# Will this change to a Trainium2 kernel pass its check?

The kernel runs 4 model parts in a row (deberta, fastc, griffin, zamba) on the 8 cores of one Trainium2 chip. It is written with Tile and Bass and kept as a source tree under src/, which a build step joins into one file. The check builds it, runs it in the instruction-level simulator with the race detector on, and compares the outputs with a reference. The source before the change passes.

## The change

~~~diff
--- a/src/schedule.py
+++ b/src/schedule.py
@@ -125,16 +125,16 @@
         za_enter.run(g)
         for h, y in enumerate((r.y0, r.y1)):
             x.gather(h, y[:], "R p q d -> S p q R d")
-    tables.fetch(g, ACT.Exp)
     za_mix.run(g)
     za_close.residual(g)
     sp.dma_start(out=g.outs[2][:, :], in_=g.y_all[2][:, :, :].rearrange("t r d -> t (r d)"))
     flat = lambda t: t[:]
     with Exchange(g.tc, [z.all_sums2[:], z.outs0[:], z.outs1[:]]) as x:
-        za_close.squares(g)
-        x.gather(0, z.sums2[:], "R p q -> S p R q")
         for q, out in enumerate((z.out0, z.out1)):
             za_close.project(g, q)
+            if q == 0:
+                za_close.squares(g)
+                x.gather(0, z.sums2[:], "R p q -> S p R q")
             x.scatter(1 + q, out[:], "R p S c -> S p R c")
     za_close.root(g)
     y3 = [g.y_all[3][q * 128 : (q + 1) * 128, :, :] for q in range(2)]
--- a/src/zamba/close.py
+++ b/src/zamba/close.py
@@ -22,22 +22,23 @@
     nc, z = g.nc, g.zamba
     summed, moved, kept = g.sem.pe[0], g.sem.act[0], g.sem.dve[0]
     out, banks = ((z.out0, (0, 1, 2, 3)), (z.out1, (5, 6, 7, 4)))[q]
-    w = [stream.slot(g, W_O + i) for i in range(2)]
+    w, mg = [stream.slot(g, W_O + i) for i in range(2)], (z.mg0, z.mg1, z.mg2, z.mg3)
     done = {
-        (summed, 4): [z.mg[:], *(s[:] for s in w)],
+        (summed, 4): [*(t[:] for t in mg), *(s[:] for s in w)],
         (moved, 2): [out[:], *g.arena.held(banks[0], banks[2])],
         (kept, 2): [out[:], *g.arena.held(banks[1], banks[3])],
     }
     with g.tc.tile_critical(name=f"za_out{q}", done=done):
+        for h in range(HEADS):
+            for n in range(4):
+                at = h % 2 * D + n * 512
+                last = nc.tensor.matmul(g.arena.bank(banks[n]), lhsT=mg[h][:, q * 128 : (q + 1) * 128], rhs=w[h // 2][:, at : at + 512], start=h == 0, stop=h == HEADS - 1)
+                if h == HEADS - 1:
+                    last.then_inc(summed, 1)
         for n in range(4):
-            bank = g.arena.bank(banks[n])
-            for h in range(HEADS):
-                at = h % 2 * D + n * 512
-                last = nc.tensor.matmul(bank, lhsT=z.mg[:, h, q * 128 : (q + 1) * 128], rhs=w[h // 2][:, at : at + 512], start=h == 0, stop=h == HEADS - 1)
-            last.then_inc(summed, 1)
             engine, copy, sem = (nc.vector, nc.vector.tensor_copy, kept) if n % 2 else (nc.scalar, nc.scalar.copy, moved)
             engine.wait_ge(summed, n + 1)
-            copy(out[:, 2 * n : 2 * n + 2, :], bank.rearrange("p (s c) -> p s c", s=2)).then_inc(sem, 1)
+            copy(out[:, 2 * n : 2 * n + 2, :], g.arena.bank(banks[n]).rearrange("p (s c) -> p s c", s=2)).then_inc(sem, 1)
 def root(g):
     z = g.zamba
     added, rooted = g.sem.dve[0], g.sem.pool[0]
--- a/src/zamba/enter.py
+++ b/src/zamba/enter.py
@@ -1,5 +1,6 @@
 from concourse import mybir
 from src.common import clock, stream
+from src.zamba import links
 from src.zamba.config import BLOCKS, EPS, GET, HEADS, IN, K, PUT, T, TAPS
 from src.zamba.plan import U_COLS, W_U, W_Z
 ACT, ALU, AXIS = mybir.ActivationFunctionType, mybir.AluOpType, mybir.AxisListType
@@ -25,28 +26,34 @@
     pool.tensor_tensor(root, root, g.c.root[:].to_broadcast([128, 2]), ALU.pow).then_inc(rooted, 1)
 def run(g):
     nc, z, arena = g.nc, g.zamba, g.arena
-    made, swept, spread, timed = g.sem.pe[:4]
-    curved, softened = g.sem.act[:2]
-    added, scaled, stepped = g.sem.dve[:3]
+    made, swept, spreads, timed, linked, turned = g.sem.pe[:6]
+    curved, softened, faded = g.sem.act[:3]
+    added, scaled, stepped, masked, gapped, valued = g.sem.dve[:6]
     rooted = g.sem.pool[0]
     slots = [stream.slot(g, n) for n in (W_U, W_U + 1, W_Z, W_Z + 1)]
     done = {
         (made, 1 + BLOCKS + HEADS): [z.h[:], z.w_dt[:], *(s[:] for s in slots)],
         (swept, BLOCKS): [z.raw[:], z.taps[:]],
-        (spread, 1): [z.ones[:], g.c.ones[:]],
-        (curved, BLOCKS + 1): [z.u[:], z.gate[:], *arena.held(4, 5)],
+        (spreads, 3): [z.ones[:], g.c.ones[:], z.sel[:], z.dt[:]],
+        (curved, BLOCKS + 1): [z.u[:], z.gate[:]],
         (softened, 1): [z.rate[:]],
-        (added, 5): [z.all_sums[:], z.root[:], z.diag[:], g.c.eye32[:], *arena.held(6)],
+        (added, 5): [z.all_sums[:], z.root[:], z.diag[:]],
         (rooted, 1): [g.c.root[:]],
-        (scaled, 1 + BLOCKS + HEADS): [z.scale[:], z.gate[:], *arena.held(0, 2)],
+        (scaled, 1 + BLOCKS + HEADS): [z.scale[:], z.gate[:], *arena.held(0)],
         (timed, 1): [g.c.eye32[:]],
-        (stepped, 3): [z.step[:], z.one[:], z.dt[:], z.by[:], *arena.held(7)],
+        (stepped, 3): [z.step[:], z.one[:]],
+        (linked, 1): [],
+        (masked, 3): [z.link[:], z.tri[:], *arena.held(2)],
+        (gapped, 2 * HEADS): arena.held(6, 7),
+        (faded, HEADS): [z.fade[:]],
+        (turned, HEADS): [g.c.eye[:]],
+        (valued, 2 * HEADS): [z.v[:], z.by[:], *arena.held(4, 5)],
     }
     with g.tc.tile_critical(name="za_in", done=done):
         clock.keep(g, 7, 8)
         for n in range(4):
             make(g, n, slots, made, scaled)
-        scales(g, added, rooted, spread)
+        scales(g, added, rooted, spreads)
         take(g, 0, made, scaled)
         nc.scalar.wait_ge(scaled, 1)
         nc.scalar.activation(z.dt[:, 0, :], z.dt[:, 0, :], ACT.Softplus, bias=z.rate[:, 0:1]).then_inc(softened, 1)
@@ -58,6 +65,15 @@
                 make(g, n + 3, slots, made, scaled)
             if n == 3:
                 steps(g, softened, stepped, timed)
+            if n == 4:
+                links.links(g, curved, linked, masked)
+            if n == 5:
+                links.spread(g, stepped, spreads)
+            if 5 <= n < 5 + HEADS:
+                links.gaps(g, n - 5, spreads, gapped)
+            if n > BLOCKS:
+                links.values(g, n - 1 - BLOCKS, curved, turned, valued)
+                links.fade(g, n - 1 - BLOCKS, gapped, faded)
         nc.scalar.wait_ge(scaled, 1 + BLOCKS + HEADS)
         nc.scalar.activation(z.gate[:], z.gate[:], ACT.Silu).then_inc(curved, 1)
 def bank_of(g, n):
@@ -90,7 +106,7 @@
         out = z.gate[:, n - 1 - BLOCKS, :]
     dve.wait_ge(made, n + 1)
     dve.tensor_tensor(out, bank_of(g, n), scale, ALU.mult).then_inc(scaled, 1)
-def scales(g, added, rooted, spread):
+def scales(g, added, rooted, spreads):
     nc, z, bank = g.nc, g.zamba, g.arena.bank(6)[:, 0:T]
     root_of(g, z.all_sums[:], z.root[:], IN, EPS, added, rooted)
     nc.vector.wait_ge(rooted, 1)
@@ -99,8 +115,8 @@
     nc.tensor.wait_ge(added, 4)
     for q in range(2):
         last = nc.tensor.matmul(bank[:, q * 128 : (q + 1) * 128], lhsT=z.ones[:], rhs=z.diag[:, q, :], start=True, stop=True)
-    last.then_inc(spread, 1)
-    nc.vector.wait_ge(spread, 1)
+    last.then_inc(spreads, 1)
+    nc.vector.wait_ge(spreads, 1)
     nc.vector.tensor_copy(z.scale[:], bank).then_inc(added, 1)
     nc.vector.wait_ge(added, 5)
 def sweep(g, n, swept, scaled, curved):
--- /dev/null
+++ b/src/zamba/links.py
@@ -0,0 +1,45 @@
+from concourse import mybir
+from src.common.arena import BF16
+from src.zamba.config import GET, HEADS, PUT, T
+ACT, ALU = mybir.ActivationFunctionType, mybir.AluOpType
+def links(g, curved, linked, masked):
+    nc, z = g.nc, g.zamba
+    bank = g.arena.bank(3)[:, 0 : T + 128]
+    put, get = z.u[:, PUT, :], z.u[:, GET, :]
+    nc.tensor.wait_ge(curved, 2)
+    nc.tensor.matmul(bank[:, 0:T], lhsT=put[:, 0:128], rhs=get, start=True, stop=True)
+    nc.tensor.matmul(bank[:, T:], lhsT=put[:, 128:], rhs=get[:, 128:], start=True, stop=True).then_inc(linked, 1)
+    nc.vector.wait_ge(linked, 1)
+    for cols in (slice(0, 128), slice(T, T + 128)):
+        nc.vector.tensor_tensor(z.link[:, cols], bank[:, cols], z.tri[:], ALU.mult).then_inc(masked, 1)
+    nc.vector.tensor_copy(z.link[:, 128:T], bank[:, 128:T]).then_inc(masked, 1)
+def spread(g, stepped, spreads):
+    pe, z = g.nc.tensor, g.zamba
+    pe.wait_ge(stepped, 3)
+    for h in range(HEADS):
+        last = pe.matmul(g.arena.bank(6 + h // 2)[:, h % 2 * T : h % 2 * T + T], lhsT=z.sel[:, h, :], rhs=z.dt[:, 1, :], start=True, stop=True)
+        if h % 2:
+            last.then_inc(spreads, 1)
+def gaps(g, h, spreads, gapped):
+    dve, z = g.nc.vector, g.zamba
+    bank = g.arena.bank(6 + h // 2)[:, h % 2 * T : h % 2 * T + T]
+    dve.wait_ge(spreads, 2 + h // 2)
+    for q, (src, to) in enumerate(((bank, slice(0, T)), (bank[:, 128:], slice(T, T + 128)))):
+        dve.tensor_scalar(z.fade[:, h, to], src, z.by[:, 1, q, h : h + 1], 0.0, ALU.subtract, ALU.min).then_inc(gapped, 1)
+def fade(g, h, gapped, faded):
+    act, z = g.nc.scalar, g.zamba
+    act.wait_ge(gapped, 2 * h + 2)
+    act.activation(z.fade[:, h, :], z.fade[:, h, :], ACT.Exp).then_inc(faded, 1)
+def values(g, h, curved, turned, valued):
+    nc, z = g.nc, g.zamba
+    bank = g.arena.bank(4 + h % 2, BF16)[:, 0:T].rearrange("p (q e) -> p q e", q=2)
+    nc.tensor.wait_ge(curved, HEADS + 2)
+    if h >= 2:
+        nc.tensor.wait_ge(valued, 2 * (h - 1))
+    for q in range(2):
+        last = nc.tensor.transpose(bank[:, q, :], z.u[:, h, q * 128 : (q + 1) * 128], g.c.eye[:])
+    last.then_inc(turned, 1)
+    nc.vector.wait_ge(turned, h + 1)
+    for q in range(2):
+        nc.vector.tensor_scalar(z.v[:, h, q, :], bank[:, q, :], z.by[:, 0, q, h : h + 1], None, ALU.mult).then_inc(valued, 1)
+
--- a/src/zamba/mix.py
+++ b/src/zamba/mix.py
@@ -1,106 +1,54 @@
 from concourse import mybir
-from src.common.arena import BF16
-from src.zamba.config import GET, HEADS, PUT, T
+from src.zamba.config import HEADS, T
 from src.zamba.plan import G_O
 ACT, ALU = mybir.ActivationFunctionType, mybir.AluOpType
 def run(g):
-    nc, z, arena = g.nc, g.zamba, g.arena
-    linked, spread, turned, mixed = g.sem.pe[:4]
-    faded, squared, gained = g.sem.act[:3]
-    masked, gapped, weighed, valued, skipped = g.sem.dve[:5]
+    z, arena = g.zamba, g.arena
+    mixed = g.sem.pe[0]
+    squared, gained = g.sem.act[:2]
+    weighed, skipped = g.sem.dve[:2]
     gated = g.sem.pool[0]
     done = {
-        (linked, 1): [],
-        (masked, 3): [z.tri[:], *arena.held(3)],
-        (spread, HEADS): [z.sel[:], z.dt[:]],
-        (gapped, 2 * HEADS): arena.held(4, 5),
-        (faded, HEADS): [],
         (weighed, HEADS): [z.fade[:], z.link[:]],
-        (turned, HEADS): [z.u[:], g.c.eye[:]],
-        (valued, 2 * HEADS): [z.by[:], *arena.held(6)],
         (mixed, HEADS): [z.v[:], z.w[:]],
-        (skipped, HEADS): [z.u[:], z.skip[:], *arena.held(0)],
+        (skipped, HEADS): [z.u[:], z.skip[:], *arena.held(6, 7)],
         (gated, HEADS): [z.gate[:]],
         (squared, HEADS): [z.sq2[:]],
-        (gained, HEADS): [z.m[:], z.mg[:], z.cols[:]],
+        (gained, 1): [z.mg0[:]],
+        (gained, 2): [z.mg1[:]],
+        (gained, 3): [z.mg2[:]],
+        (gained, HEADS): [z.mg3[:], z.m[:], z.cols[:]],
     }
     with g.tc.tile_critical(name="za_mix", done=done):
-        gaps(g, 0, spread, weighed, gapped)
-        links(g, linked, masked)
-        for s in range(HEADS + 2):
+        for s in range(HEADS + 1):
             if s < HEADS:
-                if s:
-                    gaps(g, s, spread, weighed, gapped)
-                fade(g, s, gapped, faded)
-                values(g, s, turned, mixed, valued)
-            if 1 <= s <= HEADS:
-                weigh(g, s - 1, faded, masked, mixed, weighed)
-                mix(g, s - 1, weighed, valued, skipped, mixed)
-            if s >= 2:
-                finish(g, s - 2, mixed, skipped, gated, squared, gained)
-def links(g, linked, masked):
-    nc, z = g.nc, g.zamba
-    bank = g.arena.bank(3)[:, 0 : T + 128]
-    put, get = z.u[:, PUT, :], z.u[:, GET, :]
-    nc.tensor.matmul(bank[:, 0:T], lhsT=put[:, 0:128], rhs=get, start=True, stop=True)
-    nc.tensor.matmul(bank[:, T:], lhsT=put[:, 128:], rhs=get[:, 128:], start=True, stop=True).then_inc(linked, 1)
-    nc.vector.wait_ge(linked, 1)
-    for cols in (slice(0, 128), slice(T, T + 128)):
-        nc.vector.tensor_tensor(z.link[:, cols], bank[:, cols], z.tri[:], ALU.mult).then_inc(masked, 1)
-    nc.vector.tensor_copy(z.link[:, 128:T], bank[:, 128:T]).then_inc(masked, 1)
-def gaps(g, h, spread, weighed, gapped):
-    nc, z = g.nc, g.zamba
-    bank = g.arena.bank(4 + h % 2)[:, 0:T]
-    if h >= 2:
-        nc.tensor.wait_ge(gapped, 2 * (h - 1))
-    nc.tensor.matmul(bank, lhsT=z.sel[:, h, :], rhs=z.dt[:, 1, :], start=True, stop=True).then_inc(spread, 1)
-    nc.vector.wait_ge(spread, h + 1)
-    if h >= 2:
-        nc.vector.wait_ge(weighed, h - 1)
-    for q, (src, to) in enumerate(((bank, slice(0, T)), (bank[:, 128:], slice(T, T + 128)))):
-        nc.vector.tensor_scalar(z.fade[:, h % 2, to], src, z.by[:, 1, q, h : h + 1], 0.0, ALU.subtract, ALU.min).then_inc(gapped, 1)
-def fade(g, h, gapped, faded):
-    act, z = g.nc.scalar, g.zamba
-    act.wait_ge(gapped, 2 * h + 2)
-    act.activation(z.fade[:, h % 2, :], z.fade[:, h % 2, :], ACT.Exp).then_inc(faded, 1)
-def values(g, h, turned, mixed, valued):
-    nc, z = g.nc, g.zamba
-    bank = g.arena.bank(6, BF16)[:, 0:T].rearrange("p (q e) -> p q e", q=2)
-    if h:
-        nc.tensor.wait_ge(valued, 2 * h)
-    for q in range(2):
-        last = nc.tensor.transpose(bank[:, q, :], z.u[:, h, q * 128 : (q + 1) * 128], g.c.eye[:])
-    last.then_inc(turned, 1)
-    nc.vector.wait_ge(turned, h + 1)
-    if h >= 2:
-        nc.vector.wait_ge(mixed, h - 1)
-    for q in range(2):
-        nc.vector.tensor_scalar(z.v[:, h % 2, q, :], bank[:, q, :], z.by[:, 0, q, h : h + 1], None, ALU.mult).then_inc(valued, 1)
-def weigh(g, h, faded, masked, mixed, weighed):
+                weigh(g, s, mixed, weighed)
+                mix(g, s, weighed, skipped, mixed)
+            if s:
+                finish(g, s - 1, mixed, skipped, gated, squared, gained)
+def weigh(g, h, mixed, weighed):
     dve, z = g.nc.vector, g.zamba
-    dve.wait_ge(faded, h + 1)
-    dve.wait_ge(masked, 3)
     if h >= 2:
         dve.wait_ge(mixed, h - 1)
-    dve.tensor_tensor(z.w[:, h % 2, :], z.fade[:, h % 2, :], z.link[:], ALU.mult).then_inc(weighed, 1)
-def mix(g, h, weighed, valued, skipped, mixed):
+    dve.tensor_tensor(z.w[:, h % 2, :], z.fade[:, h, :], z.link[:], ALU.mult).then_inc(weighed, 1)
+def mix(g, h, weighed, skipped, mixed):
     pe, z = g.nc.tensor, g.zamba
-    bank = g.arena.bank(h % 2)[:, 0:T]
+    bank = g.arena.bank(6 + h % 2)[:, 0:T]
     pe.wait_ge(weighed, h + 1)
-    pe.wait_ge(valued, 2 * h + 2)
     if h >= 2:
         pe.wait_ge(skipped, h - 1)
-    pe.matmul(bank, lhsT=z.v[:, h % 2, 0, :], rhs=z.w[:, h % 2, 0:T], start=True, stop=False)
-    pe.matmul(bank[:, 128:], lhsT=z.v[:, h % 2, 1, :], rhs=z.w[:, h % 2, T:], start=False, stop=True).then_inc(mixed, 1)
+    pe.matmul(bank, lhsT=z.v[:, h, 0, :], rhs=z.w[:, h % 2, 0:T], start=True, stop=False)
+    pe.matmul(bank[:, 128:], lhsT=z.v[:, h, 1, :], rhs=z.w[:, h % 2, T:], start=False, stop=True).then_inc(mixed, 1)
 def finish(g, h, mixed, skipped, gated, squared, gained):
     nc, z, m = g.nc, g.zamba, g.zamba.m[:, h % 2, :]
     nc.vector.wait_ge(mixed, h + 1)
     if h >= 2:
-        nc.vector.wait_ge(gained, h - 1)
-    nc.vector.scalar_tensor_tensor(m, z.u[:, h, :], z.skip[:, h : h + 1], g.arena.bank(h % 2)[:, 0:T], ALU.mult, ALU.add).then_inc(skipped, 1)
+        nc.vector.wait_ge(squared, h - 1)
+    nc.vector.scalar_tensor_tensor(m, z.u[:, h, :], z.skip[:, h : h + 1], g.arena.bank(6 + h % 2)[:, 0:T], ALU.mult, ALU.add).then_inc(skipped, 1)
     nc.gpsimd.wait_ge(skipped, h + 1)
     nc.gpsimd.tensor_tensor(m, m, z.gate[:, h, :], ALU.mult).then_inc(gated, 1)
     nc.scalar.wait_ge(gated, h + 1)
+    out = (z.mg0, z.mg1, z.mg2, z.mg3)[h]
+    nc.scalar.activation(out[:], m, ACT.Copy, scale=z.cols[:, G_O + h : G_O + h + 1]).then_inc(gained, 1)
     nc.scalar.activation(z.sq2[:, h, :], m, ACT.Square).then_inc(squared, 1)
-    nc.scalar.activation(z.mg[:, h, :], m, ACT.Copy, scale=z.cols[:, G_O + h : G_O + h + 1]).then_inc(gained, 1)
 
--- a/src/zamba/plan.py
+++ b/src/zamba/plan.py
@@ -33,12 +33,15 @@
     "step": (5248, [HEADS, T], F32),
     "by": (6272, [P, 2, 2, HEADS], F32),
     "link": (6336, [P, T + 128], F32),
-    "fade": (7872, [P, 2, T + 128], F32),
-    "w": (10944, [P, 2, T + 128], BF16),
-    "v": (12480, [P, 2, 2, P], BF16),
+    "fade": (7872, [P, HEADS, T + 128], F32),
+    "w": (14016, [P, 2, T + 128], BF16),
+    "v": (15552, [P, HEADS, 2, P], BF16),
     "m": (18944, [P, 2, T], F32),
     "sq2": (20992, [P, HEADS, T], BF16),
-    "mg": (23040, [P, HEADS, T], BF16),
+    "mg0": (23040, [P, T], BF16),
+    "mg1": (23552, [P, T], BF16),
+    "mg2": (24064, [P, T], BF16),
+    "mg3": (24576, [P, T], BF16),
     "x": (25088, [P, 2, COLS], BF16),
     "y0": (26112, [P, COLS], BF16),
     "y1": (26624, [P, COLS], BF16),
~~~

## Review

The diff moves zamba tiles inside src/zamba/plan.py: fade grows to HEADS slots at 7872, w goes to 14016, v to 15552, and mg splits into four tiles. Which tiles of src/zamba/plan.py lie at these offsets?

~~~text
$ cat -n src/zamba/plan.py | sed -n '1,80p'
1	import concourse.bass as bass
2	from src.common.arena import BF16, F32, P
3	from src.common.stream import rows
4	from src.zamba.config import BLOCKS, COLS, HEADS, K, T, TAPS, V
5	G_A, G_O, TAP = 0, 16, 20
6	U_COLS = 1024
7	NCOLS = TAP + TAPS * BLOCKS
8	W_Z, W_U, W_O = 25, 27, 29
9	NEXT = 31
10	CONSTS = {
11	    "rows": (0, [64, P], BF16),
12	    "cols": (256, [P, NCOLS], F32),
13	    "skip": (448, [P, HEADS], BF16),
14	    "head": (480, [HEADS, 2], BF16),
15	    "rate": (512, [HEADS, 2], F32),
16	    "raw_dt": (544, [P, 2 * K, HEADS], BF16),
17	    "w_dt": (672, [P, K, HEADS], BF16),
18	    "tri": (736, [P, P], F32),
19	    "ones": (1248, [P, P], F32),
20	    "sel": (1760, [HEADS, HEADS, P], F32),
21	    "one": (3808, [HEADS, T], F32),
22	    "taps": (4832, [P, BLOCKS, TAPS, P], BF16),
23	}
24	END = 10976
25	WORK = {
26	    "scale": (0, [P, T], F32),
27	    "sq": (1024, [P, T], F32),
28	    "sums": (2048, [P, 2], F32),
29	    "all_sums": (2080, [P, 8, 2], F32),
30	    "root": (2144, [P, 2], F32),
31	    "diag": (2176, [P, 2, P], F32),
32	    "dt": (3200, [HEADS, 2, T], F32),
33	    "step": (5248, [HEADS, T], F32),
34	    "by": (6272, [P, 2, 2, HEADS], F32),
35	    "link": (6336, [P, T + 128], F32),
36	    "fade": (7872, [P, 2, T + 128], F32),
37	    "w": (10944, [P, 2, T + 128], BF16),
38	    "v": (12480, [P, 2, 2, P], BF16),
39	    "m": (18944, [P, 2, T], F32),
40	    "sq2": (20992, [P, HEADS, T], BF16),
41	    "mg": (23040, [P, HEADS, T], BF16),
42	    "x": (25088, [P, 2, COLS], BF16),
43	    "y0": (26112, [P, COLS], BF16),
44	    "y1": (26624, [P, COLS], BF16),
45	    "sums2": (27136, [P, 2], F32),
46	    "all_sums2": (27168, [P, 8, 2], F32),
47	    "root2": (27232, [P, 2], F32),
48	    "h": (29184, [P, 8, T], BF16),
49	    "raw": (33280, [P, BLOCKS, 3 + T], BF16),
50	    "u": (36416, [P, BLOCKS, T], BF16),
51	    "gate": (39488, [P, HEADS, T], BF16),
52	    "out0": (43296, [P, 8, COLS], BF16),
53	    "out1": (47392, [P, 8, COLS], BF16),
54	    "outs0": (51488, [P, 8, COLS], BF16),
55	    "outs1": (55584, [P, 8, COLS], BF16),
56	}
57	def loads(ins, pid):
58	    w = lambda n: ins["zamba_w_" + n]
59	    out = {}
60	    for h in range(2):
61	        out[W_Z + h] = [(i * 4 * 512, rows(w("z"), i * K + 4 * h, i * K + 4 * h + 4)) for i in range(2)]
62	        out[W_U + h] = []
63	        for i in range(2):
64	            part = rows(w("u"), i * K + 4 * h, i * K + 4 * h + 4)
65	            first = i * 4 * U_COLS
66	            out[W_U + h] += [(first, part[:, :, bass.ds(pid * 512, 512)], 0, U_COLS), (first + 512, part[:, :, V:], 0, U_COLS)]
67	        out[W_O + h] = [(0, rows(w("o"), 2 * h, 2 * h + 2))]
68	    return out
~~~

The table gives fade 7872, w 10944, v 12480 with nothing listed between 13504 (12480 plus 2*2*128*2, given P 128) and m at 18944; no lifetimes were shown. The first diff hunk is in src/schedule.py: which other tiles are placed beside the zamba work area?

~~~text
$ cat -n src/schedule.py | sed -n '1,80p'
1	from concourse import mybir
2	from src.common import stream, tables
3	from src.common.arena import BF16, WORK, recut
4	from src.common.exchange import Exchange
5	from src.deberta import attend as de_attend, ffn as de_ffn, load as de_load, mix as de_mix, plan as de_plan, project as de_project
6	from src.deberta.config import HALO, OWN, ROWS
7	from src.fastc import attend as fc_attend, close as fc_close, conv as fc_conv, half as fc_half, load as fc_load, plan as fc_plan, project as fc_project
8	from src.griffin import enter as gr_enter, load as gr_load, mlp as gr_mlp, plan as gr_plan, recur as gr_recur, rows as gr_rows
9	from src.griffin.config import CHUNKS, MAIN, TAIL_AT
10	from src.zamba import close as za_close, enter as za_enter, load as za_load, mix as za_mix, plan as za_plan
11	ACT = mybir.ActivationFunctionType
12	def place(g):
13	    g.loads = de_plan.loads(g.ins) | fc_plan.loads(g.ins) | gr_plan.loads(g.ins) | za_plan.loads(g.ins, g.c.pid)
14	    shift = lambda plan, by: {n: (at + by, *rest) for n, (at, *rest) in plan.items()}
15	    fc_at = max(de_plan.END, za_plan.END)
16	    gr_at = fc_at + fc_plan.END
17	    work = gr_at + gr_plan.END
18	    lay = lambda name, consts, at, plan: g.arena.lay(name, shift(consts, at) | shift(plan, work), WORK)
19	    g.deberta = lay("de", de_plan.CONSTS, 0, de_plan.WORK)
20	    g.fastc = lay("fc", fc_plan.CONSTS, fc_at, fc_plan.WORK)
21	    g.griffin = lay("gr", gr_plan.CONSTS, gr_at, gr_plan.WORK)
22	    g.zamba = lay("za", za_plan.CONSTS, 0, za_plan.WORK)
23	    dram = lambda name, shape: g.nc.dram_tensor(name, shape, BF16)
24	    g.y_all = [dram("y0_all", [8, OWN, 768]), dram("y1_all", [8, OWN, 512]), dram("y2_all", [512, 8, 128]), dram("y3_all", [256, 8, 256])]
25	def run(g):
26	    place(g)
27	    de_load.slots(g)
28	    de_load.run(g)
29	    fc_load.clear(g)
30	    gr_load.clear(g)
31	    fc_load.run(g)
32	    gr_load.run(g)
33	    deberta(g)
34	    fastc(g)
35	    griffin(g)
36	    zamba(g)
37	def deberta(g):
38	    d = g.deberta
39	    de_project.run(g)
40	    with Exchange(g.tc, [d.mixr[:]]) as x:
41	        de_attend.run(g)
42	        x.scatter(0, recut(d.mixt[:, 0:ROWS], [d.mixt[:].ap[0], [OWN, 8], [1, ROWS]]), "R p S a -> S p R a")
43	    tables.fetch(g, ACT.Gelu_apprx_tanh)
44	    de_mix.run(g)
45	    stream.feed(g, 5, 11, 1)
46	    fc_load.prepare(g)
47	    de_ffn.run(g)
48	    stream.feed(g, 12, 14)
49	    tables.fetch(g, ACT.Silu)
50	def fastc(g):
51	    d, f = g.deberta, g.fastc
52	    fc_half.run(g, 1)
53	    tables.fetch(g, ACT.Exp)
54	    za_load.run(g)
55	    with Exchange(g.tc, [f.kts[:], f.vs[0:OWN, :, :]]) as x:
56	        fc_project.keys(g)
57	        x.gather(0, f.own[:].rearrange("p k t -> p (k t)"), "R p f -> S p R f")
58	        x.gather(1, f.v[HALO : HALO + OWN, :], "R p f -> S p R f")
59	    fc_project.queries(g)
60	    with Exchange(g.tc, [g.y_all[0][:, :, :]]) as x:
61	        fc_attend.run(g)
62	        x.gather(0, d.y[HALO : HALO + OWN, :], "R p f -> S R p f")
63	    stream.feed(g, 15, 23, 2)
64	    tables.fetch(g, ACT.Sigmoid)
65	    fc_conv.run(g)
66	    stream.feed(g, 24, 25)
67	    fc_half.run(g, 2)
68	    stream.feed(g, 26, 26)
69	def griffin(g):
70	    f, r, sp = g.fastc, g.griffin, g.nc.sync
71	    for t in (r.u, r.tail_u):
72	        g.nc.gpsimd.memset(t[:, 0:3], 0.0)
73	    with Exchange(g.tc, [r.h[:]]) as x:
74	        fc_close.run(g)
75	        gr_enter.scale(g)
76	        x.gather(0, r.own[:].rearrange("p k t -> p (k t)"), "R p f -> S p R f")
77	    gr_load.prepare(g)
78	    tables.fetch(g, ACT.Gelu_apprx_tanh)
79	    lanes = (slice(0, 96), slice(96, 128))
80	    with Exchange(g.tc, [*(r.us[at, :, :] for at in lanes), g.y_all[1][:, :, :]]) as x:
~~~

Lines 12 to 22 put the griffin and zamba work tables on the same base, work, so r.y0 and r.y1, which the context lines of the first hunk gather just before za_mix, share a region with fade, w and v. What stands around those gathers, and are they still in flight while za_enter runs?

~~~text
$ cat -n src/schedule.py | sed -n '80,159p'
80	    with Exchange(g.tc, [*(r.us[at, :, :] for at in lanes), g.y_all[1][:, :, :]]) as x:
81	        gr_enter.run(g)
82	        for i, u in enumerate((r.uc[0:MAIN, :], r.tail_uc[TAIL_AT, :])):
83	            view = r.us[lanes[i], :, :].rearrange_multi_partition("(r q) k t -> r q k t", r=8)
84	            x.gather(i, u.rearrange_multi_partition("(q k) t -> q k t", k=CHUNKS), "R q k t -> S R q k t", view)
85	        x.gather(2, f.y[HALO : HALO + OWN, :], "R p f -> S R p f")
86	    stream.feed(g, 27, 28, 3)
87	    tables.fetch(g, ACT.Exp)
88	    za_load.prepare(g)
89	    za_load.join(g, 25)
90	    za_load.join(g, 26)
91	    gr_rows.residual(g)
92	    with Exchange(g.tc, [r.mixr[at, :, :] for at in lanes]) as x:
93	        gr_recur.run(g)
94	        for i, mix in enumerate((r.mix[0:MAIN, :], r.tail_mix[TAIL_AT, :])):
95	            view = r.mixr[lanes[i], :, :].rearrange_multi_partition("(r q) k a -> r q k a", r=8)
96	            x.scatter(i, mix.rearrange_multi_partition("(q k) (s a) -> q k s a", k=CHUNKS, s=8), "R q k S a -> S R q k a", view)
97	    za_load.join(g, 27)
98	    with Exchange(g.tc, [r.hs2[:], r.xts[:]]) as x:
99	        gr_rows.run(g)
100	        x.gather(0, r.ht[:].rearrange("p k t -> p (k t)"), "R p f -> S p R f")
101	        x.scatter(1, r.xt[:], "R p S a -> S p R a")
102	    tables.fetch(g, ACT.Gelu_apprx_tanh)
103	    za_load.join(g, 28)
104	    with Exchange(g.tc, [r.parts0[:]]) as x:
105	        gr_mlp.run(g, 0)
106	        x.scatter(0, r.part0[:], "R p S t -> S p R t")
107	    stream.feed(g, 29, 30, 4)
108	def zamba(g):
109	    r, z, sp = g.griffin, g.zamba, g.nc.sync
110	    g.nc.gpsimd.memset(z.raw[:, :, 0:3], 0.0)
111	    with Exchange(g.tc, [r.parts1[:], z.h[:], z.all_sums[:]]) as x:
112	        gr_mlp.run(g, 1)
113	        x.scatter(0, r.part1[:], "R p S t -> S p R t")
114	        tables.fetch(g, ACT.Softplus)
115	        gr_mlp.add_up(g, 0)
116	        x.gather(1, r.yt0[:], "R p t -> S p R t")
117	        za_enter.squares(g, r.yt0)
118	        x.gather(2, z.sums[:], "R p q -> S p R q")
119	    gr_mlp.add_up(g, 1)
120	    stream.hold(g, 5)
121	    for i in range(2):
122	        sp.dma_start(out=g.outs[i][:, :], in_=g.y_all[i][:, :, :].rearrange("r p f -> (r p) f"))
123	    y2 = g.y_all[2][:, :, :].rearrange("(h q p) r d -> h p q r d", h=2, p=128)
124	    with Exchange(g.tc, [y2[0], y2[1]]) as x:
125	        za_enter.run(g)
126	        for h, y in enumerate((r.y0, r.y1)):
127	            x.gather(h, y[:], "R p q d -> S p q R d")
128	    tables.fetch(g, ACT.Exp)
129	    za_mix.run(g)
130	    za_close.residual(g)
131	    sp.dma_start(out=g.outs[2][:, :], in_=g.y_all[2][:, :, :].rearrange("t r d -> t (r d)"))
132	    flat = lambda t: t[:]
133	    with Exchange(g.tc, [z.all_sums2[:], z.outs0[:], z.outs1[:]]) as x:
134	        za_close.squares(g)
135	        x.gather(0, z.sums2[:], "R p q -> S p R q")
136	        for q, out in enumerate((z.out0, z.out1)):
137	            za_close.project(g, q)
138	            x.scatter(1 + q, out[:], "R p S c -> S p R c")
139	    za_close.root(g)
140	    y3 = [g.y_all[3][q * 128 : (q + 1) * 128, :, :] for q in range(2)]
141	    with Exchange(g.tc, y3) as x:
142	        for q, y in enumerate((z.y0, z.y1)):
143	            za_close.finish(g, q)
144	            x.gather(q, y[:], "R p c -> S p R c")
145	    for q in range(2):
146	        sp.dma_start(out=g.outs[3][q * 128 : (q + 1) * 128, :], in_=y3[q].rearrange("t r d -> t (r d)"))
~~~

The same lines of src/schedule.py place griffin and zamba work at one base, which leaves open the griffin offsets themselves. What are the griffin work offsets, in particular of y0 and y1 against fade 7872 to 14016, w to 15552 and v to 17600?

~~~text
$ grep -rnE '\": \([0-9]+, |^END|^WORK|^CONSTS' src/griffin/plan.py
9:CONSTS = {
10:    "rows": (0, [P, P], BF16),
11:    "cols": (256, [P, NCOLS], F32),
12:    "half": (384, [P, 2], F32),
13:    "decay": (416, [P, 3], F32),
14:    "gain": (448, [P, 2, KI], BF16),
15:    "flat": (480, [P, 2 * SIDE_BY_SIDE + D], BF16),
16:    "taps": (2944, [P, TAPS, P], BF16),
17:    "tail_taps": (3968, [SIDE_BY_SIDE, TAPS, TAIL], BF16),
18:    "w_in_tail": (4288, [P, KI, SIDE_BY_SIDE], BF16),
19:    "w_gate_tail": (5120, [P, CHUNKS, SIDE_BY_SIDE], BF16),
21:END = 7200
22:WORK = {
23:    "hs": (0, [104, IN], BF16),
24:    "own": (1024, [P, KI, 96], BF16),
25:    "ss": (1792, [104, 4], F32),
26:    "x": (1856, [OWN, IN], BF16),
27:    "mixr": (2880, [P, CHUNKS, OWN], BF16),
28:    "sq2": (4160, [OWN, 2, IN], F32),
29:    "xh": (8256, [OWN, 2, D], BF16),
30:    "ht": (12352, [P, KD, OWN], BF16),
31:    "xt": (13376, [P, KD, OWN], BF16),
32:    "h": (14848, [P, 8, KI * 96], BF16),
33:    "act": (14848, [P, 2, 256], BF16),
34:    "hid0": (15872, [P, KF, 256], BF16),
35:    "hid1": (17408, [P, KF, 256], BF16),
36:    "us": (20992, [P, CHUNKS, T], BF16),
37:    "hs2": (20992, [P, 8, KD * OWN], BF16),
38:    "side": (31232, [P, T], BF16),
39:    "tail_side": (32256, [SIDE_BY_SIDE, T], BF16),
40:    "u": (33280, [P, 3 + T], BF16),
41:    "tail_u": (34336, [SIDE_BY_SIDE, 3 + T], BF16),
42:    "uc": (35392, [P, T], BF16),
43:    "tail_uc": (36416, [SIDE_BY_SIDE, T], BF16),
44:    "mix": (37440, [P, T], BF16),
45:    "tail_mix": (38464, [SIDE_BY_SIDE, T], BF16),
46:    "th": (39488, [SIDE_BY_SIDE, 2, 256], F32),
47:    "xts": (41632, [P, 8, OWN], BF16),
48:    "keep": (43296, [P, 2, T], F32),
49:    "gate": (47392, [P, 2, T], F32),
(49 lines in all)
~~~

src/schedule.py lines 124 to 127 gather r.y0 and r.y1 after za_enter.run in one Exchange, and the griffin listing stopped at line 49, before y0. The new v (15552 to 17600) overlaps act, hid0 and hid1 and new fade overlaps xh and ht. What offsets do the remaining griffin tiles have, y0 and y1 first?

~~~text
$ cat -n src/griffin/plan.py | sed -n '47,64p'
47	    "xts": (41632, [P, 8, OWN], BF16),
48	    "keep": (43296, [P, 2, T], F32),
49	    "gate": (47392, [P, 2, T], F32),
50	    "feed": (51488, [P, 2, T], F32),
51	    "part0": (43296, [P, KD, 256], BF16),
52	    "part1": (47392, [P, KD, 256], BF16),
53	    "parts0": (51488, [P, 8, 256], BF16),
54	    "parts1": (55584, [P, 8, 256], BF16),
55	    "yt0": (59680, [P, 256], BF16),
56	    "yt1": (60192, [P, 256], BF16),
57	    "y0": (42656, [P, 2, P], BF16),
58	    "y1": (13504, [P, 2, P], BF16),
59	}
60	def loads(ins):
61	    w = lambda n: ins["griffin_w_" + n]
62	    out = {W_IN: [], W_GATE: []}
63	    for i, n in enumerate("yu"):
64	        halves = w(n)[:, :].rearrange("(h p k) n -> h p (k n)", h=2, p=P)
~~~

Line 58 answers: y1 is at 13504, length 2*128*2 = 512 with P 128, so to 14016; new fade ends at 7872+4*384*4 = 14016 and covers it, with T 256 and HEADS 4 still to be shown. The old v ended at 13504. Hazard one is fade written in za_in before the y1 gather. How does arena.lay treat tiles that share bytes?

~~~text
$ cat -n src/common/arena.py | sed -n '1,80p'
1	from types import SimpleNamespace
2	from concourse import bass, mybir
3	BF16 = mybir.dt.bfloat16
4	F32 = mybir.dt.float32
5	SIZE = {BF16: 2, F32: 4}
6	P = 128
7	CONSTS = (16512, 16512 + 5632)
8	WEIGHTS = (CONSTS[1], CONSTS[1] + 9 * 12288)
9	WORK = (WEIGHTS[1], 229344)
10	class Arena:
11	    def __init__(self, nc):
12	        self.nc, self.at, self.first, self.placed = nc, {}, {}, {}
13	        self.slab = nc.alloc_sbuf_tensor("slab", [P, (WORK[1] - CONSTS[0]) // 4], F32)
14	        self.pairs = [nc.alloc_psum_tensor(f"pair{i}", [P, 1024], F32) for i in range(2)]
15	        self.singles = [nc.alloc_psum_tensor(f"bank{i}", [P, 512], F32) for i in range(4, 8)]
16	    def place(self, region, name, shape, dtype=BF16):
17	        at = self.at.setdefault(region, region[0])
18	        self.at[region] = at + -(-nbytes(shape, dtype) // 32) * 32
19	        self.first[name] = at
20	        assert self.at[region] <= region[1], f"{name}: region ends at {region[1]}, needs {self.at[region]}"
21	        return self.put(name, shape, dtype, at)
22	    def put(self, name, shape, dtype, at):
23	        tensor = self.nc.alloc_sbuf_tensor_at(name, list(shape), dtype, offset=at)
24	        self.placed[tensor.name] = tensor
25	        return tensor
26	    def over(self, old, name, shape, dtype=BF16):
27	        return self.nc.alloc_sbuf_tensor_at(name, list(shape), dtype, offset=self.first[old])
28	    def restart(self, region, at=None):
29	        self.at[region] = region[0] if at is None else at
30	    def lay(self, layer, plan, region):
31	        out = SimpleNamespace()
32	        for name, (at, shape, dtype) in plan.items():
33	            assert at % 32 == 0 and region[0] + at + nbytes(shape, dtype) <= region[1], f"{layer} {name}: {at} + {nbytes(shape, dtype)}"
34	            setattr(out, name, self.put(f"{layer}_{name}", shape, dtype, region[0] + at))
35	        return out
36	    def bank(self, i, dtype=F32):
37	        ap = self.pairs[i // 2][:, i % 2 * 512 : i % 2 * 512 + 512] if i < 4 else self.singles[i - 4][:]
38	        return ap if dtype == F32 else ap.bitcast(dtype)
39	    def pair(self, i, width):
40	        return self.pairs[i][:].rearrange("p (b n) -> p b n", b=2)[:, :, 0:width]
41	    def whole(self, ap):
42	        return self.placed[ap.tensor.name][:]
43	    def held(self, *banks):
44	        return [self.pairs[b // 2][:] if b < 4 else self.singles[b - 4][:] for b in banks]
45	def nbytes(shape, dtype):
46	    size = SIZE[dtype]
47	    for n in shape[1:]:
48	        size *= n
49	    return size
50	def recut(view, steps):
51	    return bass.AP(view.tensor, view.offset, steps)
~~~

src/common/arena.py lines 22 to 35 place each tile with alloc_sbuf_tensor_at at a fixed offset, so no slot release guards shared bytes. This leaves open when y1 is written and read. Where in src does y0 or y1 appear?

~~~text
$ grep -rnE '\by[01]\b|alloc_sbuf_tensor_at|^HEADS|^T\b|^T,|^P\b|HEADS =|HEADS, ' src
src/griffin/config.py:1:T, D, W, F = 512, 1024, 1280, 3072
src/griffin/mlp.py:69:    parts, yt, y = ((r.parts0, r.yt0, r.y0), (r.parts1, r.yt1, r.y1))[h]
src/griffin/rows.py:8:    y1 = g.y_all[1][:, :, :].rearrange("r p f -> (r p) f")
src/griffin/rows.py:9:    g.nc.sync.dma_start(out=g.griffin.x[:], in_=y1[bass.ds(g.c.pid * OWN, OWN), :])
src/griffin/plan.py:57:    "y0": (42656, [P, 2, P], BF16),
src/griffin/plan.py:58:    "y1": (13504, [P, 2, P], BF16),
src/deberta/config.py:1:T, D, HEADS, E, F = 768, 768, 12, 64, 3072
src/schedule.py:126:        for h, y in enumerate((r.y0, r.y1)):
src/schedule.py:142:        for q, y in enumerate((z.y0, z.y1)):
src/common/arena.py:6:P = 128
src/common/arena.py:23:        tensor = self.nc.alloc_sbuf_tensor_at(name, list(shape), dtype, offset=at)
src/common/arena.py:27:        return self.nc.alloc_sbuf_tensor_at(name, list(shape), dtype, offset=self.first[old])
src/fastc/config.py:1:T, D, HEADS, E, F = 768, 512, 8, 64, 2048
src/fastc/plan.py:3:from src.fastc.config import D, F, FC, HEADS, KC, OWN, ROWS, T, TAPS
src/fastc/plan.py:28:    "qz": (41632, [P, HEADS, ROWS], BF16),
src/fastc/plan.py:36:    "stat": (37536, [ROWS, HEADS, 4], F32),
src/fastc/attend.py:2:from src.fastc.config import D, E, HEADS, KC, OWN, ROWS, STREAM
src/zamba/mix.py:3:from src.zamba.config import GET, HEADS, PUT, T
src/zamba/config.py:1:T, D, V, HEADS, N = 256, 2048, 4096, 4, 128
src/zamba/config.py:5:PUT, GET = HEADS, HEADS + 1
src/zamba/close.py:3:from src.zamba.config import COLS, D, EPS, HEADS, T, V
src/zamba/close.py:50:    outs, y = ((z.outs0, z.y0), (z.outs1, z.y1))[q]
src/zamba/plan.py:4:from src.zamba.config import BLOCKS, COLS, HEADS, K, T, TAPS, V
src/zamba/plan.py:14:    "head": (480, [HEADS, 2], BF16),
src/zamba/plan.py:15:    "rate": (512, [HEADS, 2], F32),
src/zamba/plan.py:20:    "sel": (1760, [HEADS, HEADS, P], F32),
src/zamba/plan.py:21:    "one": (3808, [HEADS, T], F32),
src/zamba/plan.py:32:    "dt": (3200, [HEADS, 2, T], F32),
src/zamba/plan.py:33:    "step": (5248, [HEADS, T], F32),
src/zamba/plan.py:40:    "sq2": (20992, [P, HEADS, T], BF16),
src/zamba/plan.py:41:    "mg": (23040, [P, HEADS, T], BF16),
src/zamba/plan.py:43:    "y0": (26112, [P, COLS], BF16),
src/zamba/plan.py:44:    "y1": (26624, [P, COLS], BF16),
src/zamba/plan.py:51:    "gate": (39488, [P, HEADS, T], BF16),
src/zamba/enter.py:3:from src.zamba.config import BLOCKS, EPS, GET, HEADS, IN, K, PUT, T, TAPS
src/zamba/enter.py:64:    return g.arena.bank((n - 1) % 3)[:, 0:T] if n else g.arena.bank(3)[0:HEADS, 0:T]
src/zamba/enter.py:84:    scale = z.scale[:] if n else z.scale[0:HEADS, :]
src/zamba/enter.py:127:            last = nc.tensor.transpose(bank[:, at : at + HEADS], z.dt[:, i, q * 128 : (q + 1) * 128], g.c.eye32[0:HEADS, 0:HEADS])
src/zamba/load.py:7:from src.zamba.config import BLOCKS, GET, HEADS, K, PUT, TAPS, V
src/zamba/load.py:44:        dve.tensor_copy(z.sel[:], g.c.eye32[0:HEADS, 0:HEADS].unsqueeze(2).to_broadcast([HEADS, HEADS, P])).then_inc(rated, 1)
~~~

src/zamba/config.py line 1 gives T 256 and HEADS 4, so fade does end at 14016; y1 appears by name in src/griffin/mlp.py line 69 and src/schedule.py line 126. Does src/griffin/mlp.py write y1 in add_up, before za_in, and do its lines touch hid0 or hid1, which the new v overlaps?

~~~text
$ cat -n src/griffin/mlp.py | sed -n '28,90p'
28	            if f >= 2:
29	                nc.scalar.wait_ge(met, f - 1)
30	            nc.scalar.activation(r.act[:, f % 2, :], arena.bank(f % 2 * 2)[:, 0:HALF], ACT.Gelu_apprx_tanh).then_inc(bent, 1)
31	            nc.vector.wait_ge(made, 2 * f + 2)
32	            nc.vector.wait_ge(bent, f + 1)
33	            nc.vector.tensor_tensor(hid[:, f, :], r.act[:, f % 2, :], arena.bank(f % 2 * 2 + 1)[:, 0:HALF], ALU.mult).then_inc(met, 1)
34	        for j in range(KD):
35	            narrow(g, h, j, met, moved, kept, summed)
36	def widen(g, h, f, made, met):
37	    pe, r, w = g.nc.tensor, g.griffin, stream.slot(g, W_MLP)
38	    if f >= 2:
39	        pe.wait_ge(met, f - 1)
40	    for i in range(2):
41	        out = g.arena.bank(f % 2 * 2 + i)[:, 0:HALF]
42	        for k in range(KD):
43	            at = (i * KD + k) * 384 + f * 128
44	            last = pe.matmul(out, lhsT=w[:, at : at + 128], rhs=r.hs2[:, 4 * h : 4 * h + 4, k * OWN : (k + 1) * OWN], start=k == 0, stop=k == KD - 1)
45	            if h == f == i == k == 0:
46	                stream.arrived(g, last)
47	        last.then_inc(made, 1)
48	def narrow(g, h, j, met, moved, kept, summed):
49	    nc, r, w = g.nc, g.griffin, stream.slot(g, W_DOWN)
50	    hid, part = ((r.hid0, r.part0), (r.hid1, r.part1))[h]
51	    out = g.arena.bank(4 + j % 4)[:, 0:HALF]
52	    engine, copy, sem = (nc.vector, nc.vector.tensor_copy, kept) if j % 2 else (nc.scalar, nc.scalar.copy, moved)
53	    if j >= 4:
54	        nc.tensor.wait_ge(sem, (j - 4) // 2 + 1)
55	    for f in range(KF):
56	        if j == 0:
57	            nc.tensor.wait_ge(met, f + 1)
58	        last = nc.tensor.matmul(out, lhsT=w[:, f * D + j * 128 : f * D + j * 128 + 128], rhs=hid[:, f, :], start=f == 0, stop=f == KF - 1)
59	        if h == 1 and j == f == 0:
60	            stream.free(g, W_MLP, last)
61	    last.then_inc(summed, 1)
62	    engine.wait_ge(summed, j + 1)
63	    copy(part[:, j, :], out).then_inc(sem, 1)
64	def add_up(g, h):
65	    nc, r, arena = g.nc, g.griffin, g.arena
66	    summed, turned = g.sem.pe[:2]
67	    filed, written = g.sem.act[:2]
68	    total, bank = arena.bank(0)[:, 0:HALF], arena.bank(2, BF16)[:, 0:HALF].rearrange("p (q d) -> p q d", q=2)
69	    parts, yt, y = ((r.parts0, r.yt0, r.y0), (r.parts1, r.yt1, r.y1))[h]
70	    done = {
71	        (summed, 1): [parts[:], r.xts[:]],
72	        (filed, 1): [yt[:], *arena.held(0)],
73	        (turned, 1): [yt[:], g.c.eye[:]],
74	        (written, 1): [y[:], *arena.held(2)],
75	    }
76	    with g.tc.tile_critical(name=f"gr_sum{h}", done=done):
77	        first = nc.tensor.matmul(total, lhsT=g.c.eye[:], rhs=r.xts[:, 4 * h : 4 * h + 4, :], start=True, stop=False)
78	        if h == 1:
79	            stream.free(g, W_DOWN, first)
80	        for c in range(8):
81	            last = nc.tensor.matmul(total, lhsT=g.c.eye[:], rhs=parts[:, c, :], start=False, stop=c == 7)
82	        last.then_inc(summed, 1)
83	        nc.scalar.wait_ge(summed, 1)
84	        nc.scalar.copy(yt[:], total).then_inc(filed, 1)
85	        nc.tensor.wait_ge(filed, 1)
86	        for q in range(2):
87	            last = nc.tensor.transpose(bank[:, q, :], yt[:, q * 128 : (q + 1) * 128], g.c.eye[:])
88	        last.then_inc(turned, 1)
89	        nc.scalar.wait_ge(turned, 1)
90	        nc.scalar.copy(y[:], bank).then_inc(written, 1)
~~~

Lines 69 and 90 of src/griffin/mlp.py answer: add_up writes y1 on the scalar engine, before za_in in program order, and line 58 reads hid1. Open is when y1 is read, through x.gather after za_enter.run at src/schedule.py 124 to 127. Does the Exchange of src/common/exchange.py read its source at the gather or at another moment, and with what wait?

~~~text
$ cat -n src/common/exchange.py | sed -n '1,70p'
1	GROUP = [list(range(8))]
2	class Exchange:
3	    def __init__(self, tc, outs):
4	        self.outs, self.context = outs, tc.collective(replica_groups=GROUP, shared_outs=list(outs), sems=len(outs))
5	    def __enter__(self):
6	        self.cc = self.context.__enter__()
7	        return self
8	    def __exit__(self, *error):
9	        return self.context.__exit__(*error)
10	    def scatter(self, i, src, pattern, view=None):
11	        self._send(i, src, view, rearrange=pattern)
12	    def gather(self, i, src, pattern, view=None):
13	        self._send(i, src, view, repeat=pattern)
14	    def _send(self, i, src, view, **pattern):
15	        out = self.outs[i] if view is None else view
16	        inc = self.cc.remote_dma_broadcast_einops(out, src, remote_sem=self.cc.sems[i], **pattern)
17	        self.cc.wait_inc(self.cc.sems[i], inc, acquire=[self.outs[i]])
~~~

src/common/exchange.py line 16 answers: the send is issued at the gather with the source handed to remote_dma_broadcast_einops, and line 17 passes the expected increment to wait_inc with acquire=[self.outs[i]]. Open is how the read of y1 is ordered with the fade writes of za_in. Does the library track overlapping fixed-offset tensors by address, and does it refuse or report a stale read?

~~~text
$ grep -rnE 'alloc_sbuf_tensor_at|overlap|stale|overwritten|uninit|another tensor' lib/concourse
(library or docs, not printed)
~~~

The matches in lib/concourse did not show how tensors placed at fixed offsets over each other are ordered; src/common/arena.py line 23 still leaves this open. Do the pages in docs say whether tile_critical orders accesses by address, and what the simulator reports for a read of bytes that another tensor has written since?

~~~text
$ grep -rnE '(same (bytes|memory|address)|overlapping|alias|another tensor|other tensor|last written|unwritten|uninitiali[sz]ed|stale|raw tensor)' docs
(library or docs, not printed)
~~~

The docs matches pointed to docs/trainium-docs/programming-models/02-tile.md line 154: tensors that alloc_sbuf_tensor_at puts on shared bytes under different names count as aliases, and outside a section's body and at its edges Tile keeps their accesses in order as if they overlapped in a single tensor. Open is the order for fade and y1 and the report. What do lines 140 to 200 say of a later read through the older alias?

~~~text
$ cat -n docs/trainium-docs/programming-models/02-tile.md | sed -n '138,200p'
(library or docs, not printed)
~~~

Line 154 of docs/trainium-docs/programming-models/02-tile.md gives the order for such aliases; the report for a stale read was not shown. Computed: fade head 3 spans 12480 to 14016 and y1 spans 13504 to 14016. Still open: banks 2 to 7 within za_in, engine order there, and the moved squares. Does the check stop at the y1 gather?

## Verdict

1. The change moves the gaps, Exp and value steps into za_in, enlarges fade to HEADS slots and moves w and v.
2. src/schedule.py lines 17 to 22 give griffin and zamba work one base. src/common/arena.py lines 22 to 35 place tiles at fixed offsets, so no slot release protects shared bytes.
3. src/griffin/plan.py line 58 puts y1 at 13504, length 2*128*2 = 512, end 14016. Before, v began at 12480 with length 2*2*128*2 = 1024 and ended at 13504, just below y1. Now fade begins at 7872 with length 4*384*4 = 6144 and ends at 14016, so head 3 (from 12480) covers y1.
4. src/griffin/mlp.py line 90 writes y1 in add_up, before za_in. The new za_in writes all fade heads. src/schedule.py lines 124 to 127 gather y1 after za_enter.run, and src/common/exchange.py line 16 sends it there.
5. gr_y1 and za_fade are placed by alloc_sbuf_tensor_at on shared bytes under different names, so by line 154 of Tile's manual they are aliases, kept in order outside a section's body and at its edges as if they overlapped in a single tensor: y1 write, fade write, gather. No race or cycle follows here; the gather reads bytes that now belong to fade.
6. The new v (15552 to 17600) overlaps hid1, read at src/griffin/mlp.py line 58 in narrow, before za_in. The same alias order closes this.
7. Open, not fully read: PSUM banks and engine order in za_in, and the moved squares. They weigh less than step 4. The result is likely a bad read.

Forecast: bad read.

## The check

~~~text
tile_stack_deberta_fastc_griffin_zamba.py: 42 modules, 2255 lines
E   concourse.bass_interp.WorkerFailure: Worker process crashed during simulation: 4 (exit code 1), 5 (exit code 1), 8 (exit code 1)
E   Worker 4 raised RuntimeError: Attempt to read data for sbuf tensor timed_kernel/gr_y1_263 (id: 154) accessed memory that's potentially conflicting with
E     - timed_kernel/za_fade_286 (debug: Some(OpDebugInfo(OpDebugInfoData { op_name: None, tensorizer_id: None, filename: Some("tile_stack_deberta_fastc_griffin_zamba.py"), lineno: Some(26), bass_funcname: Some("common_arena__Arena.put"), kernel_name: Some("test_tile_stack_deberta_fastc_griffin_zamba:timed_kernel"), 
E    [len(self.mem_ids) = 199]
E   caused by RuntimeError: in instruction I-3777: OpDebugInfo(OpDebugInfoData { op_name: None, tensorizer_id: None, filename: Some("tile_stack_deberta_fastc_griffin_zamba.py"), lineno: Some(126), bass_funcname: Some("common_exchange__Exchange._send"), kernel_name: Some("test_tile_stack_deberta_fastc_griffin_zamba:timed_kernel"), 
E   (The other workers' errors are in this exception's `raised`, and on stderr.)
1 failed
~~~

## Finding the cause

The report answers: the send at src/common/exchange.py stops on gr_y1 bytes that za_fade holds, in worker 4; workers 5 and 8 crashed too, their messages not printed. y1 at src/griffin/plan.py line 58 is to get another offset, and the za_in orders, open before, remain. What do run and bank_of of src/zamba/enter.py show for banks and engine order once y1 has moved?

~~~text
$ cat -n src/zamba/enter.py | sed -n '27,106p'
27	def run(g):
28	    nc, z, arena = g.nc, g.zamba, g.arena
29	    made, swept, spreads, timed, linked, turned = g.sem.pe[:6]
30	    curved, softened, faded = g.sem.act[:3]
31	    added, scaled, stepped, masked, gapped, valued = g.sem.dve[:6]
32	    rooted = g.sem.pool[0]
33	    slots = [stream.slot(g, n) for n in (W_U, W_U + 1, W_Z, W_Z + 1)]
34	    done = {
35	        (made, 1 + BLOCKS + HEADS): [z.h[:], z.w_dt[:], *(s[:] for s in slots)],
36	        (swept, BLOCKS): [z.raw[:], z.taps[:]],
37	        (spreads, 3): [z.ones[:], g.c.ones[:], z.sel[:], z.dt[:]],
38	        (curved, BLOCKS + 1): [z.u[:], z.gate[:]],
39	        (softened, 1): [z.rate[:]],
40	        (added, 5): [z.all_sums[:], z.root[:], z.diag[:]],
41	        (rooted, 1): [g.c.root[:]],
42	        (scaled, 1 + BLOCKS + HEADS): [z.scale[:], z.gate[:], *arena.held(0)],
43	        (timed, 1): [g.c.eye32[:]],
44	        (stepped, 3): [z.step[:], z.one[:]],
45	        (linked, 1): [],
46	        (masked, 3): [z.link[:], z.tri[:], *arena.held(2)],
47	        (gapped, 2 * HEADS): arena.held(6, 7),
48	        (faded, HEADS): [z.fade[:]],
49	        (turned, HEADS): [g.c.eye[:]],
50	        (valued, 2 * HEADS): [z.v[:], z.by[:], *arena.held(4, 5)],
51	    }
52	    with g.tc.tile_critical(name="za_in", done=done):
53	        clock.keep(g, 7, 8)
54	        for n in range(4):
55	            make(g, n, slots, made, scaled)
56	        scales(g, added, rooted, spreads)
57	        take(g, 0, made, scaled)
58	        nc.scalar.wait_ge(scaled, 1)
59	        nc.scalar.activation(z.dt[:, 0, :], z.dt[:, 0, :], ACT.Softplus, bias=z.rate[:, 0:1]).then_inc(softened, 1)
60	        for n in range(1, 1 + BLOCKS + HEADS):
61	            take(g, n, made, scaled)
62	            if n <= BLOCKS:
63	                sweep(g, n - 1, swept, scaled, curved)
64	            if n + 3 <= BLOCKS + HEADS:
65	                make(g, n + 3, slots, made, scaled)
66	            if n == 3:
67	                steps(g, softened, stepped, timed)
68	            if n == 4:
69	                links.links(g, curved, linked, masked)
70	            if n == 5:
71	                links.spread(g, stepped, spreads)
72	            if 5 <= n < 5 + HEADS:
73	                links.gaps(g, n - 5, spreads, gapped)
74	            if n > BLOCKS:
75	                links.values(g, n - 1 - BLOCKS, curved, turned, valued)
76	                links.fade(g, n - 1 - BLOCKS, gapped, faded)
77	        nc.scalar.wait_ge(scaled, 1 + BLOCKS + HEADS)
78	        nc.scalar.activation(z.gate[:], z.gate[:], ACT.Silu).then_inc(curved, 1)
79	def bank_of(g, n):
80	    return g.arena.bank((n - 1) % 3)[:, 0:T] if n else g.arena.bank(3)[0:HEADS, 0:T]
81	def make(g, n, slots, made, scaled):
82	    pe, z = g.nc.tensor, g.zamba
83	    if n >= 4:
84	        pe.wait_ge(scaled, n - 2)
85	    for k in range(K):
86	        if n == 0:
87	            w = z.w_dt[:, k, :]
88	        elif n <= BLOCKS:
89	            at = k % 4 * U_COLS + ORDER[n - 1] * 128
90	            w = slots[k // 4][:, at : at + 128]
91	        else:
92	            at = k % 4 * 512 + (n - 1 - BLOCKS) * 128
93	            w = slots[2 + k // 4][:, at : at + 128]
94	        last = pe.matmul(bank_of(g, n), lhsT=w, rhs=z.h[:, k, :], start=k == 0, stop=k == K - 1)
95	        if n == k == 0:
96	            stream.arrived(g, last)
97	    last.then_inc(made, 1)
98	def take(g, n, made, scaled):
99	    dve, z = g.nc.vector, g.zamba
100	    scale = z.scale[:] if n else z.scale[0:HEADS, :]
101	    if n == 0:
102	        out = z.dt[:, 0, :]
103	    elif n <= BLOCKS:
104	        out = z.raw[:, ORDER[n - 1], 3:]
105	    else:
106	        out = z.gate[:, n - 1 - BLOCKS, :]
~~~

The lines answer: make cycles banks 0, 1, 2 from n = 1, links runs at n == 4 and values at n > BLOCKS, with Exp and Silu on the scalar engine inside za_in. The banks of sweep and steps were not shown. Which banks do sweep and steps of src/zamba/enter.py use, and with what waits, against banks 4 to 7 of src/zamba/links.py?

~~~text
$ cat -n src/zamba/enter.py | sed -n '106,150p'
106	        out = z.gate[:, n - 1 - BLOCKS, :]
107	    dve.wait_ge(made, n + 1)
108	    dve.tensor_tensor(out, bank_of(g, n), scale, ALU.mult).then_inc(scaled, 1)
109	def scales(g, added, rooted, spreads):
110	    nc, z, bank = g.nc, g.zamba, g.arena.bank(6)[:, 0:T]
111	    root_of(g, z.all_sums[:], z.root[:], IN, EPS, added, rooted)
112	    nc.vector.wait_ge(rooted, 1)
113	    for q in range(2):
114	        nc.vector.tensor_scalar(z.diag[:, q, :], g.c.eye32[:], z.root[:, q : q + 1], None, ALU.mult).then_inc(added, 1)
115	    nc.tensor.wait_ge(added, 4)
116	    for q in range(2):
117	        last = nc.tensor.matmul(bank[:, q * 128 : (q + 1) * 128], lhsT=z.ones[:], rhs=z.diag[:, q, :], start=True, stop=True)
118	    last.then_inc(spreads, 1)
119	    nc.vector.wait_ge(spreads, 1)
120	    nc.vector.tensor_copy(z.scale[:], bank).then_inc(added, 1)
121	    nc.vector.wait_ge(added, 5)
122	def sweep(g, n, swept, scaled, curved):
123	    nc, z, b = g.nc, g.zamba, ORDER[n]
124	    out = g.arena.bank(4 + n % 2)[:, 0:T]
125	    nc.tensor.wait_ge(scaled, n + 2)
126	    if n >= 2:
127	        nc.tensor.wait_ge(curved, n - 1)
128	    for j in range(TAPS):
129	        last = nc.tensor.matmul(out, lhsT=z.taps[:, b, j, :], rhs=z.raw[:, b, j : j + T], start=j == 0, stop=j == TAPS - 1)
130	    last.then_inc(swept, 1)
131	    nc.scalar.wait_ge(swept, n + 1)
132	    nc.scalar.activation(z.u[:, b, :], out, ACT.Silu).then_inc(curved, 1)
133	def steps(g, softened, stepped, timed):
134	    nc, z, bank = g.nc, g.zamba, g.arena.bank(7)
135	    nc.vector.wait_ge(softened, 1)
136	    nc.vector.tensor_scalar(z.step[:], z.dt[:, 0, :], z.rate[:, 1:2], None, ALU.mult).then_inc(stepped, 1)
137	    nc.vector.wait_ge(stepped, 1)
138	    nc.vector.tensor_tensor_scan(z.dt[:, 1, :], z.one[:], z.step[:], 0.0, ALU.mult, ALU.add).then_inc(stepped, 1)
139	    nc.tensor.wait_ge(stepped, 2)
140	    for i in range(2):
141	        for q in range(2):
142	            at = (i * 2 + q) * HEADS
143	            last = nc.tensor.transpose(bank[:, at : at + HEADS], z.dt[:, i, q * 128 : (q + 1) * 128], g.c.eye32[0:HEADS, 0:HEADS])
144	    last.then_inc(timed, 1)
145	    nc.vector.wait_ge(timed, 1)
146	    nc.vector.tensor_copy(z.by[:].rearrange("p i q h -> p (i q h)"), bank[:, 0 : 4 * HEADS]).then_inc(stepped, 1)
~~~

The lines answer: sweep uses banks 4 and 5, steps bank 7 and scales bank 6; values waits for curved HEADS + 2 and spread for stepped 3 before reusing them. Open is the reordered close. Which banks and semaphores do residual, squares and project of src/zamba/close.py use, and does anything there touch z.m?

~~~text
$ cat -n src/zamba/close.py | sed -n '1,72p'
1	from concourse import bass, mybir
2	from src.common import stream
3	from src.zamba.config import COLS, D, EPS, HEADS, T, V
4	from src.zamba.enter import root_of
5	from src.zamba.plan import W_O
6	ACT, ALU = mybir.ActivationFunctionType, mybir.AluOpType
7	def residual(g):
8	    y2 = g.y_all[2][0:T, :, :].rearrange("(q p) r d -> p q (r d)", p=128)
9	    g.nc.sync.dma_start(out=g.zamba.x[:], in_=y2[:, :, bass.ds(g.c.pid % 4 * COLS, COLS)])
10	def squares(g):
11	    nc, z, bank = g.nc, g.zamba, g.arena.bank(4)[:, 0:2]
12	    summed, filed = g.sem.pe[0], g.sem.dve[0]
13	    done = {(summed, 1): [z.sq2[:], g.c.ones[:]], (filed, 1): [z.sums2[:], *g.arena.held(4)]}
14	    with g.tc.tile_critical(name="za_squares2", done=done):
15	        for q in range(2):
16	            for h in range(HEADS):
17	                last = nc.tensor.matmul(bank[:, q : q + 1], lhsT=z.sq2[:, h, q * 128 : (q + 1) * 128], rhs=g.c.ones[:, 0:1], start=h == 0, stop=h == HEADS - 1)
18	        last.then_inc(summed, 1)
19	        nc.vector.wait_ge(summed, 1)
20	        nc.vector.tensor_copy(z.sums2[:], bank).then_inc(filed, 1)
21	def project(g, q):
22	    nc, z = g.nc, g.zamba
23	    summed, moved, kept = g.sem.pe[0], g.sem.act[0], g.sem.dve[0]
24	    out, banks = ((z.out0, (0, 1, 2, 3)), (z.out1, (5, 6, 7, 4)))[q]
25	    w, mg = [stream.slot(g, W_O + i) for i in range(2)], (z.mg0, z.mg1, z.mg2, z.mg3)
26	    done = {
27	        (summed, 4): [*(t[:] for t in mg), *(s[:] for s in w)],
28	        (moved, 2): [out[:], *g.arena.held(banks[0], banks[2])],
29	        (kept, 2): [out[:], *g.arena.held(banks[1], banks[3])],
30	    }
31	    with g.tc.tile_critical(name=f"za_out{q}", done=done):
32	        for h in range(HEADS):
33	            for n in range(4):
34	                at = h % 2 * D + n * 512
35	                last = nc.tensor.matmul(g.arena.bank(banks[n]), lhsT=mg[h][:, q * 128 : (q + 1) * 128], rhs=w[h // 2][:, at : at + 512], start=h == 0, stop=h == HEADS - 1)
36	                if h == HEADS - 1:
37	                    last.then_inc(summed, 1)
38	        for n in range(4):
39	            engine, copy, sem = (nc.vector, nc.vector.tensor_copy, kept) if n % 2 else (nc.scalar, nc.scalar.copy, moved)
40	            engine.wait_ge(summed, n + 1)
41	            copy(out[:, 2 * n : 2 * n + 2, :], g.arena.bank(banks[n]).rearrange("p (s c) -> p s c", s=2)).then_inc(sem, 1)
42	def root(g):
43	    z = g.zamba
44	    added, rooted = g.sem.dve[0], g.sem.pool[0]
45	    done = {(added, 2): [z.all_sums2[:]], (rooted, 1): [z.root2[:], g.c.root[:]]}
46	    with g.tc.tile_critical(name="za_root2", done=done):
47	        root_of(g, z.all_sums2[:], z.root2[:], V, EPS, added, rooted)
48	def finish(g, q):
49	    nc, z = g.nc, g.zamba
50	    summed, closed = g.sem.pe[0], g.sem.dve[0]
51	    outs, y = ((z.outs0, z.y0), (z.outs1, z.y1))[q]
52	    total = g.arena.bank(2 * q)[:, 0:COLS]
53	    done = {(summed, 1): [outs[:], g.c.eye[:]], (closed, 1): [y[:], z.x[:], z.root2[:], *g.arena.held(2 * q)]}
54	    with g.tc.tile_critical(name=f"za_finish{q}", done=done):
55	        for c in range(8):
56	            last = nc.tensor.matmul(total, lhsT=g.c.eye[:], rhs=outs[:, c, :], start=c == 0, stop=c == 7)
57	        last.then_inc(summed, 1)
58	        nc.vector.wait_ge(summed, 1)
59	        nc.vector.scalar_tensor_tensor(y[:], total, z.root2[:, q : q + 1], z.x[:, q, :], ALU.mult, ALU.add).then_inc(closed, 1)
~~~

The lines answer: nothing in src/zamba/close.py touches z.m; squares uses bank 4, project banks 0 to 3 then 5, 6, 7, 4. For y1, bytes 17600 to 18112, after v and before m, are vacant in the zamba table but lie in griffin's hid1 from 17408. How does gr_mlp.run list hid1, and when is it finished?

~~~text
$ cat -n src/griffin/mlp.py | sed -n '1,30p'
1	from concourse import mybir
2	from src.common import clock, stream
3	from src.common.arena import BF16
4	from src.griffin.config import D, HALF, KD, KF, OWN
5	from src.griffin.plan import W_DOWN, W_MLP
6	ACT, ALU = mybir.ActivationFunctionType, mybir.AluOpType
7	def run(g, h):
8	    nc, r, arena = g.nc, g.griffin, g.arena
9	    made, summed = g.sem.pe[:2]
10	    bent, moved = g.sem.act[:2]
11	    met, kept = g.sem.dve[:2]
12	    w_mlp, w_down = stream.slot(g, W_MLP), stream.slot(g, W_DOWN)
13	    hid, part = ((r.hid0, r.part0), (r.hid1, r.part1))[h]
14	    done = {
15	        (made, 2 * KF): [r.hs2[:], w_mlp[:], *([g.c.ones[:]] if h == 0 else [])],
16	        (bent, KF): [],
17	        (met, KF): [r.act[:], *arena.held(0, 2)],
18	        (summed, KD): [hid[:], w_down[:]],
19	        (moved, KD // 2): [part[:], *arena.held(4, 6)],
20	        (kept, KD // 2): [part[:], *arena.held(5, 7)],
21	    }
22	    with g.tc.tile_critical(name=f"gr_mlp{h}", done=done):
23	        if h == 0:
24	            clock.keep(g, 4, 28)
25	        for f in range(KF):
26	            widen(g, h, f, made, met)
27	            nc.scalar.wait_ge(made, 2 * f + 1)
28	            if f >= 2:
29	                nc.scalar.wait_ge(met, f - 1)
30	            nc.scalar.activation(r.act[:, f % 2, :], arena.bank(f % 2 * 2)[:, 0:HALF], ACT.Gelu_apprx_tanh).then_inc(bent, 1)
~~~

The table of src/zamba/plan.py after the change leaves 17600 to 18944 unlisted, and the question of what else lies there stays open for the other layers. Which tiles of src have offsets from 8000 to 18944, so that a tile covering 17600 to 18112 would be seen?

~~~text
$ grep -rnE '\": \((8|9|1[0-8])[0-9]{3}, ' src
src/griffin/plan.py:29:    "xh": (8256, [OWN, 2, D], BF16),
src/griffin/plan.py:30:    "ht": (12352, [P, KD, OWN], BF16),
src/griffin/plan.py:31:    "xt": (13376, [P, KD, OWN], BF16),
src/griffin/plan.py:32:    "h": (14848, [P, 8, KI * 96], BF16),
src/griffin/plan.py:33:    "act": (14848, [P, 2, 256], BF16),
src/griffin/plan.py:34:    "hid0": (15872, [P, KF, 256], BF16),
src/griffin/plan.py:35:    "hid1": (17408, [P, KF, 256], BF16),
src/griffin/plan.py:58:    "y1": (13504, [P, 2, P], BF16),
src/deberta/plan.py:16:    "xr": (12960, [ROWS, D], BF16),
src/deberta/plan.py:24:    "xt": (9216, [P, KC, T], BF16),
src/deberta/plan.py:25:    "hid": (9216, [P, FC, ROWS], BF16),
src/deberta/plan.py:26:    "hi": (14208, [ROWS, D], BF16),
src/deberta/plan.py:27:    "lo": (15744, [ROWS, D], BF16),
src/deberta/plan.py:28:    "w": (18432, [P, 3, KC, P], BF16),
src/deberta/plan.py:29:    "res": (18432, [ROWS, D], F32),
src/fastc/plan.py:29:    "own": (13056, [P, KC, OWN], BF16),
src/fastc/plan.py:30:    "v": (13824, [ROWS, D], BF16),
src/fastc/plan.py:31:    "kts": (14848, [P, 8, KC * OWN], BF16),
src/fastc/plan.py:40:    "u2": (11392, [P, KC, ROWS], BF16),
src/zamba/plan.py:37:    "w": (14016, [P, 2, T + 128], BF16),
src/zamba/plan.py:38:    "v": (15552, [P, HEADS, 2, P], BF16),
src/zamba/plan.py:39:    "m": (18944, [P, 2, T], F32),
~~~

The lines answer: gr_mlp.run lists hid1 under summed KD, so it is finished in gr_mlp1, before add_up 1 writes y1. The grep showed no zamba tile from 17600 (15552 plus 4*2*128*2) to m at 18944. Does the check pass once y1 lies at 17600 to 18112?

The message names a read of gr_y1 that meets bytes written through za_fade, in the send of src/common/exchange.py line 16. The change enlarged fade in src/zamba/plan.py from two to four slots: 7872 plus 4*384*4 = 14016. y1 at src/griffin/plan.py line 58 covers 13504 to 14016, and the bases are equal (src/schedule.py lines 17 to 22). add_up writes y1 at src/griffin/mlp.py line 90; then links.gaps and links.fade, now inside za_in, write fade head 3 from 12480 to 14016; the gather of y1 at src/schedule.py line 127 follows za_enter.run and finds fade's values. Before, fade and v were written in za_mix, after the gather, and v ended at 13504.

~~~diff
--- a/src/griffin/plan.py
+++ b/src/griffin/plan.py
@@ -55,7 +55,7 @@
     "yt0": (59680, [P, 256], BF16),
     "yt1": (60192, [P, 256], BF16),
     "y0": (42656, [P, 2, P], BF16),
-    "y1": (13504, [P, 2, P], BF16),
+    "y1": (17600, [P, 2, P], BF16),
 }
 def loads(ins):
     w = lambda n: ins["griffin_w_" + n]
~~~

The gather likely finds y1 intact, since bytes 17600 to 18112 lie past the new v and before m, and hid1 is finished before add_up writes them. The check likely passes; a second fault behind the first stop cannot be excluded.

~~~text
tile_stack_deberta_fastc_griffin_zamba.py: 42 modules, 2255 lines
Relative error of output 0 in the simulator: 3.128e-03
Relative error of output 1 in the simulator: 4.646e-03
Relative error of output 2 in the simulator: 7.461e-03
Relative error of output 3 in the simulator: 8.662e-03
1 passed
~~~

## Why

The change gave fade in src/zamba/plan.py four slots, so it covered 7872 to 14016. The griffin tile y1, at 13504 to 14016 in src/griffin/plan.py on the same work base, thus shared its bytes with fade's head 3. add_up in src/griffin/mlp.py wrote y1, links.gaps and links.fade then wrote fade inside za_in, and the gather at src/schedule.py line 127, after za_enter.run, read y1. Worker 4 stopped in Exchange._send, its message naming gr_y1 and za_fade. With y1 moved to 17600 and nothing else altered, the kernel passed, which bears out the shared bytes as the cause.

To carry away: the run failed where fade was written over y1's bytes between add_up's write and the gather, while the original source and the repaired version, which both passed, kept fade, w and v off y1's bytes.

Read before the verdict: src/zamba/plan.py:1-80, src/schedule.py:1-80, src/schedule.py:80-159, src/griffin/plan.py:47-64, src/common/arena.py:1-80, src/griffin/mlp.py:28-90, src/common/exchange.py:1-70, docs/trainium-docs/programming-models/02-tile.md:138-200.
